# Will this change to a Trainium2 kernel pass its check?

The kernel runs 3 model parts in a row (fnetb, mingru, cerebras) on the 8 cores of one Trainium2 chip. It is written with Tile and Bass and kept as a source tree under src/, which a build step joins into one file. The check builds it, runs it in the instruction-level simulator with the race detector on, and compares the outputs with a reference. The source before the change passes.

## The change

~~~diff
--- a/src/cerebras/heads.py
+++ b/src/cerebras/heads.py
@@ -1,14 +1,13 @@
 from concourse import mybir
 from src.common import ring
 from src.common.ready import nudge
-from src.common.tick import wait, waits
+from src.common.tick import wait
 from src.cerebras.config import Q_BIAS
 IDENTITY = mybir.ActivationFunctionType.Identity
 def of_head(ap, i):
     return ap.rearrange("p (b h) -> p h b", h=3)[:, i]
 def query(core, ready):
     c, mem, order = core, core.mem, list(ready)
-    waits(c.PE, c.second_read)
     w = c.stream.use(*(f"cq{k}" for k in range(3)))
     for i in range(3):
         for k in order:
--- a/src/cerebras/mix.py
+++ b/src/cerebras/mix.py
@@ -1,23 +1,25 @@
 from src.common.tick import wait, waits
-def new(core, spread, valued):
+def new(core, spread):
     c, mem = core, core.mem
     wait(c.PE, c.dve, spread)
-    wait(c.PE, c.act, valued)
+    wait(c.PE, c.act, c.valued)
     for i in range(3):
         to = c.bank[1][:, 0:192].rearrange("p (b h) -> p h b", h=3)[:, i]
         ins = c.PE.matmul(to, lhsT=mem["new_v"][:, 128 * i : 128 * i + 128], rhs=mem["spread"][:, i, :], start=False, stop=i == 2, skip_group_check=True)
     return ins
-def cached(core, ready, add_new):
+def whole(core, ready, spread, receive):
     c, mem, out = core, core.mem, core.bank[1]
     order = [(i, half) for half in (0, 1) for i in (0, 1, 2)] + [(i, half) for i in range(3, 16) for half in (0, 1)]
     for i, half in order:
+        if (i, half) == (10, 0):
+            receive()
         wait(c.PE, c.dve, ready[half])
         waits(c.PE, c.stream.placed[f"value{i}"])
         for q in range(3 * i, 3 * i + 3):
             for s in (2 * half, 2 * half + 1):
                 lhsT, rhs = mem["values"][:, q, 128 * s : 128 * s + 128], mem["weights_t"][:, s, 4 * q : 4 * q + 4]
                 c.PE.matmul(out[:, 4 * q : 4 * q + 4], lhsT=lhsT, rhs=rhs, start=q == s == 0, stop=False, skip_group_check=True)
-    ins = add_new()
+    ins = new(c, spread)
     c.marks["mixed"] = c.pe, c.pe.by(ins)
     wait(c.DVE, *c.pe.now)
     v = c.dve.by(c.DVE.tensor_copy(mem["mix_t"][:], out[:, 0:192]))
--- a/src/cerebras/out.py
+++ b/src/cerebras/out.py
@@ -7,7 +7,7 @@
     wait(c.PE, c.pool, c.sliced)
     c.PE.matmul(out, lhsT=mem["ident"][:], rhs=mem["x_slice"][:], start=True, stop=False)
     c.PE.matmul(out, lhsT=mem["ones"][:], rhs=mem["o_bias"][:], start=False, stop=False)
-    warm(c, 40)
+    warm(c, 12)
     wait(c.PE, *c.links.mix.now)
     for head in range(12):
         g, i = divmod(head, 3)
--- a/src/cerebras/pair.py
+++ b/src/cerebras/pair.py
@@ -11,7 +11,6 @@
     wait(c.DVE, c.pe, k)
     piece = c.bank[3][:, 0:384].rearrange("p (i t) -> p i t", i=3)[:, :, 64:128]
     v = c.dve.by(c.DVE.tensor_copy(mem["k_out"][:].rearrange("p (i t) -> p i t", i=3), piece))
-    wait(c.POOL, *c.links.pair[4].now)
     wait(c.POOL, c.dve, v)
     c.links.to_pair(c.links.keys, c.links.sent, mem["k_in"][:], mem["k_out"][:])
     c.holds(c.dve, mem["k_out"], c.bank[3])
@@ -46,5 +45,5 @@
     ring.done(c, 4, c.act)
     c.holds(c.pe, *c.names("ident", "v_in"), c.bank[4])
     c.holds(c.act, mem["new_v"])
-    return c.act.n
+    c.valued = c.act.n
 
--- a/src/cerebras/plan.py
+++ b/src/cerebras/plan.py
@@ -4,8 +4,8 @@
     "quarter": ("const", 6624, (128, 192), BF),
     "flipped_keys": ("keys", 0, (128, 192, 128), BF), "values": ("values", 0, (128, 48, 512), BF),
     "row_in": ("act", 16896, (128, 768), BF), "rows_in": ("act", 23040, (128, 768), BF), "stat_in": ("act", 39584, (128, 8), F32),
-    "h_half": ("act", 6144, (128, 6, 128), BF), "gained": ("act", 7680, (128, 384), F32), "k_out": ("act", 9216, (128, 192), BF),
-    "k_in": ("act", 9600, (128, 192), BF), "v_out": ("act", 9984, (128, 384), BF), "v_in": ("act", 10752, (64, 384), BF),
+    "h_half": ("act", 10240, (128, 6, 128), BF), "gained": ("act", 1536, (128, 384), F32), "k_out": ("act", 11776, (128, 192), BF),
+    "k_in": ("act", 18432, (128, 192), BF), "v_out": ("act", 23040, (128, 384), BF), "v_in": ("act", 21696, (64, 384), BF),
     "all_mix": ("act", 26112, (128, 8, 192), BF),
     "all_x": ("act", 18432, (128, 8, 102), F32), "x_sent": ("act", 29600, (128, 102), F32), "h_t": ("act", 3072, (128, 12, 64), BF), "q_t": ("act", 4608, (128, 192), BF),
     "k_t": ("act", 4992, (128, 192), BF), "qk": ("act", 5376, (128, 192), F32), "new_v": ("act", 36608, (64, 384), BF),
--- a/src/common/shared.py
+++ b/src/common/shared.py
@@ -4,7 +4,7 @@
     "send": ("act", 12288, (128, 768), BF), "rows": ("act", 13824, (128, 768), BF), "keep": ("act", 15360, (128, 768), BF),
     **{f"recv{e}": ("act", 16896 + 1536 * e, (128, 768), BF) for e in range(4)},
     "stat": ("act", 39424, (128, 8), F32), "raw": ("act", 39456, (128, 12), F32), "spare": ("act", 39520, (128, 8), F32),
-    "recv4": ("act", 19968, (128, 768), BF), "own": ("act", 38528, (128, 2, 128), BF),
+    "recv4": ("act", 33120, (128, 768), BF), "own": ("act", 38528, (128, 2, 128), BF),
     "square_sums": ("act", 39552, (128, 2), F32), "diag": ("act", 13824, (128, 128), BF),
 }
 
--- a/src/plan.py
+++ b/src/plan.py
@@ -28,8 +28,8 @@
     rows.insert(rows.index(down[3]), lambda: core.stream.keep(DEEP))
     deep, shallow = (lambda: core.stream.keep(DEEP)), (lambda: core.stream.keep(DEPTH))
     rows += [*gates[1:3], shallow, *gates[3:], *keys(2, 4), *y, *o, *keys(4, 7), deep, *gated[:2], *early(0, 2), *keys(7, 10), *gated[2:], shallow]
-    rows += [*gated_down, *early(2, 4), deep, *early(4, 8), *keys(10, 14), shallow, *keys(14, 16), *later(8, 12), ("block sent",), *heads[:2], ("rows sent",)]
-    rows += [*heads[2:], *later(12, 16), *dense[:4]]
-    rows += [("mixed",), lambda: core.stream.cut_at(SHORT), *dense[4:7], ("summed",), *dense[7:9], lambda: core.stream.cut_at(RUN), *dense[9:]]
+    rows += [*keys(10, 14), *gated_down, deep, *early(2, 8), shallow, *keys(14, 16), *later(8, 12), ("block sent",), *heads[:2], ("rows sent",)]
+    rows += [*heads[2:], *later(12, 16), *dense[:7]]
+    rows += [("mixed",), lambda: core.stream.cut_at(SHORT), *dense[7:9], ("summed",), lambda: core.stream.cut_at(RUN), *dense[9:]]
     core.stream.list(rows)
 
--- a/src/schedule.py
+++ b/src/schedule.py
@@ -137,19 +137,20 @@
     summed = sums.receive(c, 3)
     rows = c.mem["rows"]
     a, d = sums.copy(c, 0, rows, [n for _, n in summed])
-    c.second = blocks.product(c, 1, counts)
+    c.gated = counts
     wait(c.POOL, *c.links.cast.now)
     wait(c.POOL, c.act, a)
     wait(c.POOL, c.dve, d)
     row_in, stat_in = c.mem["row_in"], c.mem["stat_in"][:, 0:4]
     own, other = (lambda t: lambda r: t[64 * (r % 2) : 64 * (r % 2) + 64]), (lambda t: lambda r: t[64 - 64 * (r % 2) : 128 - 64 * (r % 2)])
-    c.marks["rows sent"] = c.pool, c.links.fan_out(c.links.rows, (row_in[0:64], own(rows[:])))
+    c.links.fan_out(c.links.rows, (row_in[0:64], own(rows[:])))
+    c.marks["rows sent"] = c.pool, c.links.fan_out(c.links.others, (row_in[64:128], other(rows[:])))
     c.stream.pump()
     counted = norm.stats(c, [rows[:, 0:384], rows[:, 384:768]], cerebras.EPS, True, [(c.act, a), (c.dve, d)], quick=True)
     wait(c.POOL, *counted[1])
     stat = c.mem["stat"][:, 0:4]
-    v = c.links.fan_out(c.links.stats, (stat_in[0:64], own(stat)), await_=(c.links.rows, c.links.stats))
-    c.links.fan_out(c.links.others, (row_in[64:128], other(rows[:])), (stat_in[64:128], other(stat)))
+    c.links.fan_out(c.links.stats, (stat_in[0:64], own(stat)))
+    v = c.links.fan_out(c.links.others, (stat_in[64:128], other(stat)), await_=(c.links.rows, c.links.stats))
     c.holds(c.pool, *c.names("rows", "row_in", "stat", "stat_in"))
     c.holds(c.dve, rows)
     return v
@@ -166,8 +167,6 @@
     assert c.keys.n == BANKS
     c.stream.pump()
     normalized = intake.normalize(c, [(c.pool, arrived)], slice(0, 64))
-    a, d = sums.send(c, 4, c.second)
-    c.second_read = [(c.act, a), (c.dve, d)]
     warm(c, 24)
     ready = intake.flip(c, normalized)
     normalized = intake.normalize(c, [c.links.others.now], slice(64, 128))
@@ -177,9 +176,8 @@
     preload(c, F.Exp)
     scores.cached(c, c.keys, q, 0, 48)
     k = heads.key(c, half)
+    pair.send_key(c, k)
     residual(c)
-    pair.send_key(c, k)
-    blocks.second(c)
     scores.cached(c, c.keys, q, 48, 160)
     multiplied = scores.multiply(c, q, pair.receive_key(c))
     scored = scores.cached(c, c.keys, q, 160, 192)
@@ -189,12 +187,15 @@
     shared = lambda: pair.send_value(c, heads.value(c))
     d, a, spread = weights.rows(c, scored, new, shared)
     ready = weights.columns(c, d, a)
-    mixed = mix.cached(c, ready, lambda: mix.new(c, spread, pair.receive_value(c)))
+    mixed = mix.whole(c, ready, spread, lambda: pair.receive_value(c))
     preload(c, F.Sqrt)
     mix.exchange(c, mixed)
     c.stream.pump()
+    a, d = sums.send(c, 4, blocks.product(c, 1, c.gated))
+    c.second_read = [(c.act, a), (c.dve, d)]
 def dense_part(c):
     output.exchange(c, output.project(c))
+    blocks.second(c)
     c.stream.pump()
     c.holds(c.pool, *c.parts[0])
     wait(c.POOL, *c.dve.now)
~~~

## Review

The change moves k_out, k_in, v_out, v_in, h_half, gained and recv4, reorders the stream list, and delays the second block's send. This read is to show how src/schedule.py orders these phases and what the unchanged lines around the edits wait for.

~~~text
$ cat -n src/schedule.py | sed -n '85,164p'
85	    return sums.share(c, e, xt, flipped)
86	def gates_part(c):
87	    mem = c.mem
88	    summed = sums.receive(c, 1)
89	    c.stream.pump()
90	    c.keys.flip("a")
91	    kept = finish.rows(c, norm.stats(c, norm.halves(c), fnetb.EPS, True, summed, quick=True))
92	    c.keys.flip("aaaaaa")
93	    counted = finish.mean_square(c, kept, mingru.EPS)
94	    c.keys.flip("a")
95	    warm(c, 26)
96	    flipped = flip(c, mem["xt1"], [(c.dve, norm.diagonal(c, counted))], mem["keep"], mem["diag"], mingru.GAIN)
97	    c.keys.flip("dddd")
98	    ready = sums.share(c, 1, mem["xt1"], flipped)
99	    send_rows(c, 0, lambda r: mem["keep"][:])
100	    c.holds(c.dve, mem["keep"])
101	    c.holds(c.act, mem["keep"])
102	    preload(c, F.Sigmoid)
103	    gates.forget_and_feed(c, mem["xt1"], 0, ready[0])
104	    begun = sides.begin(c, mem["xt1"])
105	    gates.forget_and_feed(c, mem["xt1"], 1, ready[1])
106	    joined = carry.join(c, scan.ends(c))
107	    sided = sides.end(c, mem["xt1"], begun)
108	    carry.exchange(c, joined)
109	    c.stream.pump()
110	    c.late = Late(c.ACT, c.rank_on_act)
111	    prepared = trail.prepare(c, sided)
112	    c.keys.flip("aaaaaaaa")
113	    received = carry.receive(c)
114	    c.keys.flip("aaaaa")
115	    counts = trail.trail(c, carry.combine(c, received), prepared)
116	    c.stream.pump()
117	    product = lambda s: out.product(c, s, "go", 6, lambda f: (c.dve, counts[s, f]), "out_bias")
118	    sums.send(c, 2, product(1))
119	    preload(c, F.Sqrt)
120	    product(0)
121	def gated_part(c):
122	    mem = c.mem
123	    c.keys.flip("adada")
124	    summed = sums.receive(c, 2)
125	    c.stream.pump()
126	    wait(c.ACT, *c.rows_sent)
127	    ready = turn_over(c, 2, summed, mingru.EPS, False, mem["xt0"], mingru.MLP_GAIN, keep=mem["keep"], idle=16, function=F.Silu)
128	    counts = gated.up(c, mem["xt0"], ready)
129	    preload(c, F.Sqrt)
130	    c.stream.pump()
131	    sums.send(c, 3, blocks.product(c, 0, counts), s=0)
132	    c.marks["block sent"] = c.sum_sent
133	    c.stream.pump()
134	    c.keys.flip("adadadada")
135	    return counts
136	def hand_over(c, counts):
137	    summed = sums.receive(c, 3)
138	    rows = c.mem["rows"]
139	    a, d = sums.copy(c, 0, rows, [n for _, n in summed])
140	    c.second = blocks.product(c, 1, counts)
141	    wait(c.POOL, *c.links.cast.now)
142	    wait(c.POOL, c.act, a)
143	    wait(c.POOL, c.dve, d)
144	    row_in, stat_in = c.mem["row_in"], c.mem["stat_in"][:, 0:4]
145	    own, other = (lambda t: lambda r: t[64 * (r % 2) : 64 * (r % 2) + 64]), (lambda t: lambda r: t[64 - 64 * (r % 2) : 128 - 64 * (r % 2)])
146	    c.marks["rows sent"] = c.pool, c.links.fan_out(c.links.rows, (row_in[0:64], own(rows[:])))
147	    c.stream.pump()
148	    counted = norm.stats(c, [rows[:, 0:384], rows[:, 384:768]], cerebras.EPS, True, [(c.act, a), (c.dve, d)], quick=True)
149	    wait(c.POOL, *counted[1])
150	    stat = c.mem["stat"][:, 0:4]
151	    v = c.links.fan_out(c.links.stats, (stat_in[0:64], own(stat)), await_=(c.links.rows, c.links.stats))
152	    c.links.fan_out(c.links.others, (row_in[64:128], other(rows[:])), (stat_in[64:128], other(stat)))
153	    c.holds(c.pool, *c.names("rows", "row_in", "stat", "stat_in"))
154	    c.holds(c.dve, rows)
155	    return v
156	def residual(c):
157	    x_slice, row_in = c.mem["x_slice"], c.mem["row_in"]
158	    wait(c.POOL, *c.links.others.now)
159	    columns = lambda r, i: row_in[64 * i : 64 * i + 64, 192 * (r % 4) : 192 * (r % 4) + 192]
160	    c.sliced = c.links.put_in_order(c.links.slices, lambda h: x_slice[64 * h : 64 * h + 64, :], columns)
161	    c.holds(c.pool, row_in, x_slice)
162	def attention(c, arrived):
163	    mem = c.mem
164	    c.stream.pump()
~~~

Lines 136 to 161 gave the hand-over and residual order, with blocks.product(c, 1, counts) run before the row sends. What does attention do before and after the edits, and how does dense_part run?

~~~text
$ cat -n src/schedule.py | sed -n '162,240p'
162	def attention(c, arrived):
163	    mem = c.mem
164	    c.stream.pump()
165	    c.keys.flip("adadadada")
166	    assert c.keys.n == BANKS
167	    c.stream.pump()
168	    normalized = intake.normalize(c, [(c.pool, arrived)], slice(0, 64))
169	    a, d = sums.send(c, 4, c.second)
170	    c.second_read = [(c.act, a), (c.dve, d)]
171	    warm(c, 24)
172	    ready = intake.flip(c, normalized)
173	    normalized = intake.normalize(c, [c.links.others.now], slice(64, 128))
174	    warm(c, 6)
175	    q = heads.query(c, ready)
176	    half = intake.flip_others(c, normalized)
177	    preload(c, F.Exp)
178	    scores.cached(c, c.keys, q, 0, 48)
179	    k = heads.key(c, half)
180	    residual(c)
181	    pair.send_key(c, k)
182	    blocks.second(c)
183	    scores.cached(c, c.keys, q, 48, 160)
184	    multiplied = scores.multiply(c, q, pair.receive_key(c))
185	    scored = scores.cached(c, c.keys, q, 160, 192)
186	    new = scores.new(c, multiplied)
187	    c.stream.pump()
188	    scored = scores.copy(c, scored)
189	    shared = lambda: pair.send_value(c, heads.value(c))
190	    d, a, spread = weights.rows(c, scored, new, shared)
191	    ready = weights.columns(c, d, a)
192	    mixed = mix.cached(c, ready, lambda: mix.new(c, spread, pair.receive_value(c)))
193	    preload(c, F.Sqrt)
194	    mix.exchange(c, mixed)
195	    c.stream.pump()
196	def dense_part(c):
197	    output.exchange(c, output.project(c))
198	    c.stream.pump()
199	    c.holds(c.pool, *c.parts[0])
200	    wait(c.POOL, *c.dve.now)
201	    send_rows(c, 1, lambda r: c.mem["keep" if r % 2 else "rows"][:])
202	    warm(c, 90)
203	    ready = widen.flip(c, widen.normalize(c))
204	    preload(c, F.Gelu_apprx_tanh)
205	    warm(c, 12)
206	    dense.exchange(c, dense.shares(c, ready))
207	    c.holds(c.pool, *c.parts[1])
208	    warm(c, 30)
209	    last.finish(c, dense.total(c), c.third)
~~~

The change edits the address table of src/cerebras/plan.py. What are all the entries of that table and their offsets?

~~~text
$ cat -n src/cerebras/plan.py | sed -n '1,60p'
1	from src.common.arena import BF, F32
2	TENSORS = {
3	    "v_bias": ("const", 5440, (1, 384), BF), "o_bias": ("const", 6208, (1, 192), BF), "ones32": ("const", 6592, (128, 1), F32),
4	    "quarter": ("const", 6624, (128, 192), BF),
5	    "flipped_keys": ("keys", 0, (128, 192, 128), BF), "values": ("values", 0, (128, 48, 512), BF),
6	    "row_in": ("act", 16896, (128, 768), BF), "rows_in": ("act", 23040, (128, 768), BF), "stat_in": ("act", 39584, (128, 8), F32),
7	    "h_half": ("act", 6144, (128, 6, 128), BF), "gained": ("act", 7680, (128, 384), F32), "k_out": ("act", 9216, (128, 192), BF),
8	    "k_in": ("act", 9600, (128, 192), BF), "v_out": ("act", 9984, (128, 384), BF), "v_in": ("act", 10752, (64, 384), BF),
9	    "all_mix": ("act", 26112, (128, 8, 192), BF),
10	    "all_x": ("act", 18432, (128, 8, 102), F32), "x_sent": ("act", 29600, (128, 102), F32), "h_t": ("act", 3072, (128, 12, 64), BF), "q_t": ("act", 4608, (128, 192), BF),
11	    "k_t": ("act", 4992, (128, 192), BF), "qk": ("act", 5376, (128, 192), F32), "new_v": ("act", 36608, (64, 384), BF),
12	    "spread": ("act", 37376, (64, 3, 64), BF), "scores": ("act", 0, (128, 192), F32), "weights": ("act", 768, (64, 384), BF),
13	    "fourfold": ("act", 23040, (64, 3, 4, 128), BF), "weights_t": ("act", 34656, (128, 4, 192), BF), "mix_t": ("act", 36192, (128, 192), BF),
14	    "x_own": ("act", 37760, (128, 192), F32), "end_bias": ("act", 30368, (1, 192), BF),
15	    "x_slice": ("act", 30752, (128, 192), BF), "peak": ("act", 31136, (64, 16), F32), "y_own": ("act", 31200, (128, 192), BF),
16	    "wide_rows": ("act", 31584, (128, 1536), BF), "h2_t": ("act", 0, (128, 12, 128), BF), "hidden3": ("act", 3072, (128, 6, 128), BF),
17	    "shares": ("act", 6144, (128, 1536), BF), "came": ("act", 9216, (128, 8, 192), BF),
18	}
19	def by_fours(source):
20	    return source.rearrange("b h s e -> (b h s e)").rearrange("(q p x) -> p q x", p=128, x=512)
21	def keys(ins, first, last):
22	    source = by_fours(ins["cerebras_k_past"])
23	    return [(f"key{i}", source[:, 3 * i : 3 * i + 3, :], (128, 3, 512), 2) for i in range(first, last)]
24	def values(ins, tensor, first, last, key):
25	    source = by_fours(ins["cerebras_v_past"])
26	    return [(f"value{i}", source[:, 3 * i : 3 * i + 3, :], tensor, tensor[:, 3 * i : 3 * i + 3, :], key) for i in range(first, last)]
27	def heads(ins):
28	    chunks = lambda name, c: ins[f"cerebras_w_{name}"].rearrange("(k c p) d -> k p c d", p=128, c=c)
29	    return [(f"c{n}{k}", chunks(n, 2 * u)[k], (128, 2 * u, 384), u) for n, u in (("q", 2), ("k", 1), ("v", 1)) for k in range(3)]
30	def dense(ins):
31	    up = ins["cerebras_w_up"].rearrange("(k c p) d -> k p c d", p=128, c=2)
32	    down = ins["cerebras_w_down"]
33	    rows = [("co", ins["cerebras_w_o"].rearrange("(c p) d -> p c d", p=128), (128, 12, 192), 3)]
34	    return rows + [(f"cu{k}", up[k], (128, 2, 768), 2) for k in range(6)] + [(f"cd{k}", down[128 * k : 128 * k + 128, :], (128, 1536), 2) for k in range(6)]
~~~

The change moves recv4. How does src/common/shared.py place the receive buffers?

~~~text
$ cat -n src/common/shared.py | sed -n '1,60p'
1	from src.common.arena import BF, F32
2	PLAN = {
3	    "xt0": ("act", 0, (128, 2, 6, 128), BF), "xt1": ("act", 3072, (128, 2, 6, 128), BF), "hidden": ("act", 6144, (128, 12, 256), BF),
4	    "send": ("act", 12288, (128, 768), BF), "rows": ("act", 13824, (128, 768), BF), "keep": ("act", 15360, (128, 768), BF),
5	    **{f"recv{e}": ("act", 16896 + 1536 * e, (128, 768), BF) for e in range(4)},
6	    "stat": ("act", 39424, (128, 8), F32), "raw": ("act", 39456, (128, 12), F32), "spare": ("act", 39520, (128, 8), F32),
7	    "recv4": ("act", 19968, (128, 768), BF), "own": ("act", 38528, (128, 2, 128), BF),
8	    "square_sums": ("act", 39552, (128, 2), F32), "diag": ("act", 13824, (128, 128), BF),
9	}
~~~

The dense part runs output.project, output.exchange, then widening, with no blocks.second yet. Which files make up src, where would the blocks, sums and links code be found?

~~~text
$ wc -l src/*
    1 src/NAME
  206 src/build.py
    3 src/cerebras/config.py
   61 src/cerebras/dense.py
   11 src/cerebras/finish.py
   51 src/cerebras/heads.py
   51 src/cerebras/intake.py
   27 src/cerebras/keys.py
   33 src/cerebras/mix.py
   31 src/cerebras/out.py
   49 src/cerebras/pair.py
   34 src/cerebras/plan.py
   11 src/cerebras/prepare.py
   36 src/cerebras/scores.py
   50 src/cerebras/weights.py
   37 src/cerebras/widen.py
   25 src/common/arena.py
   42 src/common/columns.py
   27 src/common/consts.py
   52 src/common/core.py
   94 src/common/exchange.py
   30 src/common/flip.py
   17 src/common/held.py
   76 src/common/norm.py
    7 src/common/project.py
   15 src/common/ready.py
    7 src/common/ring.py
   18 src/common/rsqrt.py
    9 src/common/shared.py
   24 src/common/softmax.py
   94 src/common/stream.py
   45 src/common/sums.py
   21 src/common/tick.py
   19 src/fnetb/angles.py
   16 src/fnetb/columns.py
    3 src/fnetb/config.py
   23 src/fnetb/down.py
   31 src/fnetb/finish.py
   18 src/fnetb/plan.py
   31 src/fnetb/tables.py
   31 src/fnetb/tokens.py
   30 src/fnetb/up.py
   17 src/main.py
   28 src/mingru/blocks.py
   59 src/mingru/carry.py
    4 src/mingru/config.py
   53 src/mingru/gates.py
   17 src/mingru/out.py
   24 src/mingru/plan.py
   18 src/mingru/scan.py
   26 src/mingru/sides.py
   24 src/mingru/trail.py
   29 src/mingru/up.py
   34 src/plan.py
  209 src/schedule.py
 2039 total
~~~

The hidden tensor covers 6144 to 12288 of act (12 * 256 * 2 bytes), and the new h_half (10240) and k_out (11776) lie in it, while blocks.product(c, 1) moves to the end of attention. Which tensor does blocks.product read, and how is it laid out?

~~~text
$ cat -n src/mingru/blocks.py | sed -n '1,28p'
1	from concourse import bass, mybir
2	from src.common import sums
3	from src.common.tick import wait, waits
4	ADD = mybir.AluOpType.add
5	def mark_own(core):
6	    c, own, ident = core, core.mem["own"], core.mem["ident"]
7	    v = c.dve.by(c.DVE.memset(own[:], 0.0))
8	    wait(c.DVE, c.dve, v)
9	    c.dve.by(c.DVE.tensor_copy(own[:].rearrange("p b t -> p (b t)")[:, bass.ds(c.slots[0][0], 128)], ident[:]))
10	    c.holds(c.dve, own, ident)
11	def product(core, b, counts):
12	    c, mem = core, core.mem
13	    w, terms = c.stream.use(*(f"md{k}" for k in range(4))), []
14	    for f in range(8):
15	        rhs = lambda h, f=f: w[f // 2][:, f % 2, 384 * h : 384 * h + 384]
16	        terms.append((mem["hidden"][:, f, 128 * b : 128 * b + 128], rhs, (c.dve, counts[f // 2, 1])))
17	    terms.append((mem["own"][:, b, :], lambda h: mem["keep"][:, 384 * h : 384 * h + 384], c.owned))
18	    done = sums.product(c, b, terms)
19	    c.holds(c.pe, *c.names("hidden", "own", "keep"))
20	    if b:
21	        c.stream.free(*(f"md{k}" for k in range(4)))
22	    return done
23	def second(core):
24	    c, mem = core, core.mem
25	    wait(c.DVE, *c.links.pair[4].now)
26	    waits(c.DVE, c.second_read)
27	    c.dve.by(c.DVE.tensor_tensor(mem["keep"][:], mem["send"][:], mem["recv4"][:], op=ADD))
28	    c.holds(c.dve, *c.names("keep", "send", "recv4"))
~~~

Of hidden, blocks.product reads f below 8, so bytes 6144 to 10240 only. The list of src files gave src/common/sums.py, which holds send and receive. On which engines does send copy, which buffer does it fill, which waits stand before it, and which links does it use for e=4?

~~~text
$ cat -n src/common/sums.py | sed -n '1,45p'
1	from src.common.tick import wait
2	def product(core, s, terms):
3	    c, counts = core, []
4	    for h in (0, 1):
5	        for i, (lhsT, rhs, ready) in enumerate(terms):
6	            if ready:
7	                wait(c.PE, *ready)
8	            ins = c.PE.matmul(c.bank[2 * s + h][:, 0:384], lhsT=lhsT, rhs=rhs(h), start=i == 0, stop=i == len(terms) - 1)
9	        counts.append(c.pe.by(ins))
10	    c.holds(c.pe, c.bank[2 * s], c.bank[2 * s + 1])
11	    return counts
12	def copy(core, s, out, counts):
13	    c = core
14	    wait(c.ACT, c.pe, counts[0])
15	    a = c.act.by(c.ACT.copy(out[:, 0:384], c.bank[2 * s][:, 0:384]))
16	    wait(c.DVE, c.pe, counts[1])
17	    d = c.dve.by(c.DVE.tensor_copy(out[:, 384:768], c.bank[2 * s + 1][:, 0:384]))
18	    c.holds(c.act, out, c.bank[2 * s])
19	    c.holds(c.dve, out, c.bank[2 * s + 1])
20	    return a, d
21	def send(core, e, counts, s=1):
22	    c, out, into = core, core.mem["send"], core.mem[f"recv{e}"]
23	    for eng in (c.ACT, c.DVE):
24	        wait(eng, *c.links.sent.now)
25	    a, d = copy(c, s, out, counts)
26	    wait(c.POOL, c.act, a)
27	    wait(c.POOL, c.dve, d)
28	    c.sum_sent = c.pool, c.links.to_pair(c.links.pair[e], c.links.sent, into[:], out[:])
29	    c.holds(c.pool, into, out)
30	    return a, d
31	def receive(core, e):
32	    c, counts, came = core, [], core.mem[f"recv{e}"]
33	    wait(c.PE, *c.links.pair[e].now)
34	    for h in (0, 1):
35	        ins = c.PE.matmul(c.bank[h][:, 0:384], lhsT=c.mem["ident"][:], rhs=came[:, 384 * h : 384 * h + 384], start=False, stop=True, skip_group_check=True)
36	        counts.append((c.pe, c.pe.by(ins)))
37	    c.holds(c.pe, came, c.mem["ident"], c.bank[0], c.bank[1])
38	    return counts
39	def share(core, e, xt, ready):
40	    c = core
41	    for tick, n in ready:
42	        wait(c.POOL, tick, n)
43	    c.links.to_pair(c.links.shared[e], c.links.lent, xt[:, 1], xt[:, 0])
44	    c.holds(c.pool, xt)
45	    return [ready, [c.links.shared[e].now]]
~~~

The list of src files gave src/common/exchange.py at 94 lines. How do fan_out and to_pair count semaphores, and what does await_ mean?

~~~text
$ cat -n src/common/exchange.py | sed -n '1,80p'
1	from concourse.libnrt import PhysicalAddress
2	from concourse.replica_groups import get_dma_mask_from_physical, logical_to_physical_core_id
3	from src.common.tick import Tick, wait
4	ARMS = 128
5	def route(arm, rank):
6	    there = PhysicalAddress.from_phys(logical_to_physical_core_id(arm.logical - arm.logical % 8 + rank))
7	    return dict(pid=there.pnc, routing_id=there.rid, dma_engine_mask=get_dma_mask_from_physical(arm.pa.phys, there.phys))
8	def engines(to):
9	    return bin(to["dma_engine_mask"]).count("1")
10	def share_out(arm, rank):
11	    to, narrow = route(arm, rank), min(route(arm, r)["dma_engine_mask"] for r in range(8))
12	    if to["dma_engine_mask"] != narrow:
13	        to["dma_engine_mask"] &= ~narrow
14	    assert engines(to) == 8, to
15	    return to
16	class Links:
17	    def __init__(self, core):
18	        tick = lambda name: Tick(core.tc, name, fresh=True)
19	        self.core = core
20	        self.sent, self.lent, self.cast, self.read = (tick(n) for n in ("sent", "lent", "cast", "read"))
21	        self.pair, self.shared = ([tick(f"{n}{e}") for e in range(k)] for n, k in (("pair", 5), ("shared", 3)))
22	        self.ends, self.mix, self.x = (tick(n) for n in ("ends_in", "mix_in", "x_in"))
23	        self.shares = tick("shares_in")
24	        self.rows, self.stats, self.slices = (tick(n) for n in ("rows_in", "stats_in", "slices_in"))
25	        self.others, self.keys, self.news = (tick(n) for n in ("others_in", "keys_in", "news_in"))
26	        self.hello = tick("hello")
27	        self.root = [tick(f"root{i}") for i in range(3)]
28	        self.reads = dict.fromkeys(range(8), 0)
29	        self.waited = dict.fromkeys(range(8), 0)
30	    def to_pair(self, arrived, read, theirs, mine):
31	        c = self.core
32	        for arm in c.POOL.switch_core_id(n=ARMS):
33	            c.POOL.remote_dma(theirs, mine, arrived.sem, read.sem, **route(arm, arm.logical % 8 ^ 1))
34	        arrived.arrives(16)
35	        read.arrives(16)
36	        return c.pool.by(c.POOL.nop())
37	    def gather(self, arrived, theirs, mine, settle=True, pattern="R p f -> S p R f"):
38	        c, G = self.core, self.core.POOL
39	        G.remote_dma_broadcast_einops(theirs, mine, arrived.sem, self.cast.sem, repeat=pattern)
40	        self.cast.arrives(G.remote_dma_broadcast_local_sem_inc)
41	        arrived.arrives(16)
42	        if settle:
43	            wait(G, *self.cast.now)
44	        c.pool.by(G.nop())
45	    def deal(self, arrived, theirs, mine):
46	        c, G = self.core, self.core.POOL
47	        G.remote_dma_broadcast_einops(theirs, mine, arrived.sem, self.cast.sem, rearrange="R p (S f) -> S p R f")
48	        self.cast.arrives(G.remote_dma_broadcast_local_sem_inc)
49	        arrived.arrives(16)
50	        wait(G, *self.cast.now)
51	        c.pool.by(G.nop())
52	    def arms(self, send, landed=None, settle=True):
53	        c, after = self.core, dict(self.reads)
54	        for arm in c.POOL.switch_core_id(n=ARMS):
55	            rank = arm.logical % 8
56	            after[rank] = self.reads[rank] + send(arm, rank)
57	            if landed:
58	                if settle and after[rank] > self.waited[rank]:
59	                    c.POOL.wait_ge(self.read.sem, after[rank])
60	                landed(rank)
61	        self.reads = after
62	        if landed and settle:
63	            self.waited = dict(after)
64	        return c.pool.by(c.POOL.nop())
65	    def transfer(self, arm, rank, arrived, theirs, mine, by=route):
66	        to = by(arm, rank)
67	        self.core.POOL.remote_dma(theirs, mine, arrived.sem, self.read.sem, **to)
68	        return engines(to)
69	    def fan_out(self, arrived, *pieces, await_=()):
70	        G, transfer = self.core.POOL, self.transfer
71	        def send(arm, rank):
72	            to = range(rank, 8, 2) if rank < 2 else ()
73	            return sum(transfer(arm, r, arrived, theirs, mine(r), share_out) for theirs, mine in pieces for r in to)
74	        def landed(rank):
75	            for tick in await_:
76	                G.wait_ge(tick.sem, 8)
77	        arrived.arrives(8 * len(pieces))
78	        return self.arms(send, landed if await_ else None, settle=False)
79	    def put_in_order(self, arrived, theirs, mine):
80	        send = lambda arm, rank: sum(self.transfer(arm, rank, arrived, theirs(rank % 2 ^ i), mine(rank, i)) for i in (0, 1))
~~~

In src/cerebras/mix.py, what waits precede the end of whole and what does exchange issue?

~~~text
$ cat -n src/cerebras/mix.py | sed -n '1,33p'
1	from src.common.tick import wait, waits
2	def new(core, spread, valued):
3	    c, mem = core, core.mem
4	    wait(c.PE, c.dve, spread)
5	    wait(c.PE, c.act, valued)
6	    for i in range(3):
7	        to = c.bank[1][:, 0:192].rearrange("p (b h) -> p h b", h=3)[:, i]
8	        ins = c.PE.matmul(to, lhsT=mem["new_v"][:, 128 * i : 128 * i + 128], rhs=mem["spread"][:, i, :], start=False, stop=i == 2, skip_group_check=True)
9	    return ins
10	def cached(core, ready, add_new):
11	    c, mem, out = core, core.mem, core.bank[1]
12	    order = [(i, half) for half in (0, 1) for i in (0, 1, 2)] + [(i, half) for i in range(3, 16) for half in (0, 1)]
13	    for i, half in order:
14	        wait(c.PE, c.dve, ready[half])
15	        waits(c.PE, c.stream.placed[f"value{i}"])
16	        for q in range(3 * i, 3 * i + 3):
17	            for s in (2 * half, 2 * half + 1):
18	                lhsT, rhs = mem["values"][:, q, 128 * s : 128 * s + 128], mem["weights_t"][:, s, 4 * q : 4 * q + 4]
19	                c.PE.matmul(out[:, 4 * q : 4 * q + 4], lhsT=lhsT, rhs=rhs, start=q == s == 0, stop=False, skip_group_check=True)
20	    ins = add_new()
21	    c.marks["mixed"] = c.pe, c.pe.by(ins)
22	    wait(c.DVE, *c.pe.now)
23	    v = c.dve.by(c.DVE.tensor_copy(mem["mix_t"][:], out[:, 0:192]))
24	    c.holds(c.pe, *c.names("new_v", "spread", "values", "weights_t"), out)
25	    c.holds(c.dve, mem["mix_t"], out)
26	    return v
27	def exchange(core, mixed):
28	    c, mem = core, core.mem
29	    waits(c.POOL, [c.links.sent.now, c.links.lent.now])
30	    wait(c.POOL, *c.links.ends.now)
31	    wait(c.POOL, c.dve, mixed)
32	    c.links.gather(c.links.mix, mem["all_mix"][:], mem["mix_t"][:], settle=False)
33	    c.holds(c.pool, mem["mix_t"], mem["all_mix"])
~~~

Recv4 at 33120 to 34656 is the second half of wide_rows (31584 to 34656). In src/cerebras/widen.py, which engine writes wide_rows, after which waits?

~~~text
$ cat -n src/cerebras/widen.py | sed -n '1,37p'
1	from src.common import norm
2	from src.common.arena import BF
3	from src.common.flip import gained
4	from src.common.tick import wait
5	from src.cerebras.config import EPS, MLP_BIAS, MLP_GAIN
6	def normalize(core):
7	    c, mem, x, rows = core, core.mem, core.mem["all_x"], core.mem["wide_rows"]
8	    for eng in (c.DVE, c.ACT):
9	        wait(eng, *c.links.x.now)
10	    ready = norm.aggregate(c, x[:, :, 96:102], EPS, True, quick=True)
11	    wait(c.ACT, *ready[1])
12	    wait(c.DVE, *ready[0])
13	    ready = []
14	    for j, (scale, tick) in enumerate([(norm.on_dve, c.dve)] * 3 + [(norm.on_act, c.act)]):
15	        to = rows[:, 384 * j : 384 * j + 384].rearrange("p (r d) -> p r d", r=2)
16	        ready.append((tick, scale(c, to, x[:, 2 * j : 2 * j + 2, 0:96].bitcast(BF), True)))
17	    for tick in (c.dve, c.act):
18	        c.holds(tick, x, rows, mem["stat"])
19	    return ready
20	def flip(core, ready):
21	    c, mem, flipped, came = core, core.mem, {}, {}
22	    for j in (0, 3, 1, 2):
23	        wait(c.PE, *ready[j])
24	        for i in range(3):
25	            at = 384 * j + 128 * i
26	            ins = c.PE.matmul(c.bank[j][:, 128 * i : 128 * i + 128], lhsT=mem["wide_rows"][:, at : at + 128], rhs=mem["ident"][:], start=True, stop=True)
27	        flipped[j] = c.pe.by(ins)
28	    for j in (0, 3, 1, 2):
29	        eng, tick = (c.ACT, c.act) if j >= 2 else (c.DVE, c.dve)
30	        wait(eng, c.pe, flipped[j])
31	        for i in range(3):
32	            k = 3 * j + i
33	            ins = gained(c, j >= 2, mem["h2_t"][:, k, :], c.bank[j][:, 128 * i : 128 * i + 128], c.columns.col(MLP_GAIN, k), c.columns.col(MLP_BIAS, k))
34	            came[k] = (tick, tick.by(ins))
35	        c.holds(tick, mem["h2_t"], mem["cols"], c.bank[j])
36	    c.holds(c.pe, *c.names("wide_rows", "ident"), *c.bank[0:4])
37	    return {k: came[k] for pair in zip((9, 10, 11, 6, 7, 8), range(6)) for k in pair}
~~~

Widen line 16 with j = 3 writes wide_rows on ACT inside recv4, guarded by ready[1] of norm.aggregate. Mix.exchange waited for sent, and the late send(4) now follows it. Where across src are sent and second_read waited on or drained?

~~~text
$ grep -rnE '\bsent\b|second_read|\.valued|\.gated\b|fresh|links\.read|\.owned|clear|finish\(|\.free\[' src
src/schedule.py:48:    c.owned = c.dve.now
src/schedule.py:132:    c.marks["block sent"] = c.sum_sent
src/schedule.py:146:    c.marks["rows sent"] = c.pool, c.links.fan_out(c.links.rows, (row_in[0:64], own(rows[:])))
src/schedule.py:170:    c.second_read = [(c.act, a), (c.dve, d)]
src/schedule.py:209:    last.finish(c, dense.total(c), c.third)
src/common/sums.py:24:        wait(eng, *c.links.sent.now)
src/common/sums.py:28:    c.sum_sent = c.pool, c.links.to_pair(c.links.pair[e], c.links.sent, into[:], out[:])
src/common/stream.py:60:        self.placed[row[0]] = self.fly(row[3], row[1], row[2], c.free[row[4]])
src/common/tick.py:2:    def __init__(self, tc, name, fresh=False):
src/common/tick.py:3:        self.sem = tc.alloc_semaphore(name, fresh=fresh)
src/common/exchange.py:18:        tick = lambda name: Tick(core.tc, name, fresh=True)
src/common/exchange.py:20:        self.sent, self.lent, self.cast, self.read = (tick(n) for n in ("sent", "lent", "cast", "read"))
src/fnetb/tokens.py:30:    c.free["values, first half"] = [c.pe.now]
src/plan.py:31:    rows += [*gated_down, *early(2, 4), deep, *early(4, 8), *keys(10, 14), shallow, *keys(14, 16), *later(8, 12), ("block sent",), *heads[:2], ("rows sent",)]
src/mingru/trail.py:23:    c.free["values, second half"] = [c.dve.now]
src/mingru/blocks.py:17:    terms.append((mem["own"][:, b, :], lambda h: mem["keep"][:, 384 * h : 384 * h + 384], c.owned))
src/mingru/blocks.py:26:    waits(c.DVE, c.second_read)
src/mingru/carry.py:24:    c.cleared = c.dve.by(c.DVE.memset(mem["steps_t"][:, 0, :], 0.0))
src/mingru/carry.py:32:    wait(c.ACT, c.dve, c.cleared)
src/cerebras/mix.py:29:    waits(c.POOL, [c.links.sent.now, c.links.lent.now])
src/cerebras/finish.py:4:def finish(core, summed, gather):
src/cerebras/heads.py:11:    waits(c.PE, c.second_read)
src/cerebras/pair.py:16:    c.links.to_pair(c.links.keys, c.links.sent, mem["k_in"][:], mem["k_out"][:])
src/cerebras/pair.py:36:    c.links.to_pair(c.links.news, c.links.sent, mem["v_in"][:], mem["v_out"][64:128, :])
~~~

That search lists the waits on sent. For ACT's write into wide_rows, which ticks does norm.aggregate return in ready[1] and which engine produced the statistic?

~~~text
$ cat -n src/common/norm.py | sed -n '1,76p'
1	from concourse import mybir
2	from src.common.consts import EPS
3	from src.common.rsqrt import rsqrt
4	from src.common.tick import wait
5	A = mybir.AluOpType
6	IDENTITY, SQRT = mybir.ActivationFunctionType.Identity, mybir.ActivationFunctionType.Sqrt
7	def halves(core):
8	    return [core.bank[h][:, 0:384] for h in (0, 1)]
9	def stats(core, pieces, eps, centred, ready=(), keep=None, of="", quick=False):
10	    c, raw = core, core.mem["raw" + of]
11	    for i in (0, 1):
12	        if ready:
13	            wait(c.DVE, *ready[i])
14	        if keep is not None:
15	            if i:
16	                wait(c.DVE, c.act, a)
17	            wait(c.ACT, *((c.dve, v) if i else ready[1]))
18	            a = c.act.by(c.ACT.copy(keep[:, 384 * (1 - i) : 384 * (1 - i) + 384], pieces[1 - i]))
19	        v = c.dve.by(c.DVE.bn_stats(raw[:, 6 * i : 6 * i + 6], pieces[i]))
20	    if keep is not None:
21	        c.holds(c.act, keep)
22	        c.kept = a
23	    wait(c.DVE, c.dve, v)
24	    c.holds(c.dve, raw)
25	    return aggregate(c, raw[:], eps, centred, of, quick)
26	def aggregate(core, raw, eps, centred, of="", quick=False):
27	    c, st = core, core.mem["stat" + of]
28	    v = c.dve.by(c.DVE.bn_aggr(st[:, 0:2], raw))
29	    wait(c.DVE, c.dve, v)
30	    if not centred:
31	        v = c.dve.by(c.DVE.scalar_tensor_tensor(st[:, 1:2], st[:, 0:1], st[:, 0:1], st[:, 1:2], op0=A.mult, op1=A.add))
32	        wait(c.DVE, c.dve, v)
33	    if quick:
34	        return quick_root(c, v, eps, centred, of)
35	    v = rsqrt(c, st[:, 1:2], eps, st)
36	    if centred:
37	        wait(c.DVE, c.dve, v)
38	        v = c.dve.by(c.DVE.tensor_scalar(st[:, 3:4], st[:, 0:1], st[:, 2:3], -1.0, op0=A.mult, op1=A.mult))
39	    c.holds(c.dve, st)
40	    return (c.dve, v), (c.dve, v)
41	def quick_root(core, v, eps, centred, of=""):
42	    c, st, i = core, core.mem["stat" + of], EPS.index(eps)
43	    wait(c.ACT, c.dve, v)
44	    a = c.act.by(c.ACT.activation(st[:, 4:5], st[:, 1:2], SQRT, bias=c.mem["eps"][:, i : i + 1], scale=1.0))
45	    wait(c.DVE, c.act, a)
46	    v = n = c.dve.by(c.DVE.reciprocal(st[:, 2:3], st[:, 4:5]))
47	    if centred:
48	        wait(c.DVE, c.dve, v)
49	        n = c.dve.by(c.DVE.tensor_scalar(st[:, 3:4], st[:, 0:1], st[:, 2:3], -1.0, op0=A.mult, op1=A.mult))
50	    c.holds(c.dve, st)
51	    c.holds(c.act, st, c.mem["eps"])
52	    return (c.dve, v), (c.dve, n)
53	def on_dve(core, out, piece, centred, of=""):
54	    c, st = core, core.mem["stat" + of]
55	    if centred:
56	        return c.dve.by(c.DVE.tensor_scalar(out, piece, st[:, 0:1], st[:, 2:3], op0=A.subtract, op1=A.mult))
57	    return c.dve.by(c.DVE.tensor_scalar(out, piece, st[:, 2:3], None, op0=A.mult))
58	def on_act(core, out, piece, centred, of=""):
59	    c, st = core, core.mem["stat" + of]
60	    return c.act.by(c.ACT.activation(out, piece, IDENTITY, bias=st[:, 3:4] if centred else 0.0, scale=st[:, 2:3]))
61	def diagonal(core, ready):
62	    c, st, diag = core, core.mem["stat"], core.mem["diag"]
63	    wait(c.DVE, *ready[0])
64	    v = c.dve.by(c.DVE.tensor_scalar(diag[:], c.mem["ident"][:], st[:, 2:3], None, op0=A.mult))
65	    c.holds(c.dve, st, diag, c.mem["ident"])
66	    return v
67	def scale(core, pieces, centred, ready, of=""):
68	    c, st, rows, n = core, core.mem["stat" + of], core.mem["rows" + of], pieces[0].shape[1]
69	    wait(c.ACT, *ready[1])
70	    wait(c.DVE, *ready[0])
71	    wait(c.DVE, c.act, c.kept)
72	    a = on_act(c, rows[:, n:768], pieces[1], centred, of)
73	    d = on_dve(c, rows[:, 0:n], pieces[0], centred, of)
74	    c.holds(c.dve, st, rows)
75	    c.holds(c.act, st, rows)
76	    return d, a
~~~

Norm lines 43 to 52 put DVE's bn_aggr ahead of ACT's write. The search shows sent waited at sums.py 24 and mix.py 29 only, so no wait on sent follows send(4)'s increment of it. Does the changed kernel pass, or does the unwaited sent increment of send(4) count as a race?

## Verdict

1. The change delays product(1), send(4) and second, moves tiles, splits the others fan-out and reorders loads.
2. Bytes: product reads hidden f below 8, 6144 to 10240 (blocks.py 14-16); h_half starts at 10240, k_out at 11776. Recv4's bytes in wide_rows are written by DVE (j = 2) and ACT (j = 3), both after DVE statistics that follow second (widen.py 14-16, norm.py 28, 43-52). Closed.
3. Others: two pieces of 8 make 16, the total that attention and residual wait for. Closed.
4. Sent: mix.exchange formerly drained sent after keys, news and send(4) (mix.py 29). Send(4) now follows it. The whole-src search shows sums.py 24 and mix.py 29 as the waits on sent, both before that increment, so no later wait orders it. Lent is drained at the same line. Whether the detector orders that increment through the peer's pair[4] was not read; this stays open.
5. The open sent increment weighs most: likely a semaphore race.

Forecast: semaphore race.

## The check

~~~text
tile_stack_fnetb_mingru_cerebras.py: 53 modules, 1888 lines
E   concourse.bass_interp.WorkerRaceCondition: Worker process crashed during simulation: 2 (exit code 1), 3 (exit code 1), 4 (exit code 1), 5 (exit code 1), 6 (exit code 1), 7 (exit code 1), 8 (exit code 1)
E   Worker 2 raised bass_rust.SemaphoreRace: Pool (I-11877) clears semaphore 125:sent from 112 to 0 but is not ordered after these increments of it, which may then land after it:
E     Pool (I-8280) (incremented it to 112)
E   (The other workers' errors are in this exception's `raised`, and on stderr.)
1 failed
~~~

## Finding the cause

The check names semaphore 125:sent, cleared by Pool from 112 while its last increment to 112 is unordered, which confirms the open point of send(4). Do the other workers' messages in check.log name the same semaphore only, or others such as pair4?

~~~text
$ grep -rnE 'SemaphoreRace|RaceCondition|clears semaphore|incremented it' check.log
29:bass_rust.SemaphoreRace: Pool (I-11877) clears semaphore 125:sent from 112 to 0 but is not ordered after these increments of it, which may then land after it:
44:bass_rust.SemaphoreRace: Pool (I-11877) clears semaphore 125:sent from 112 to 0 but is not ordered after these increments of it, which may then land after it:
59:bass_rust.SemaphoreRace: Pool (I-11877) clears semaphore 125:sent from 112 to 0 but is not ordered after these increments of it, which may then land after it:
74:bass_rust.SemaphoreRace: Pool (I-11877) clears semaphore 125:sent from 112 to 0 but is not ordered after these increments of it, which may then land after it:
89:bass_rust.SemaphoreRace: Pool (I-11877) clears semaphore 125:sent from 112 to 0 but is not ordered after these increments of it, which may then land after it:
104:bass_rust.SemaphoreRace: Pool (I-11877) clears semaphore 125:sent from 112 to 0 but is not ordered after these increments of it, which may then land after it:
119:bass_rust.SemaphoreRace: Pool (I-11877) clears semaphore 125:sent from 112 to 0 but is not ordered after these increments of it, which may then land after it:
134:E   concourse.bass_interp.WorkerRaceCondition: Worker process crashed during simulation: 2 (exit code 1), 3 (exit code 1), 4 (exit code 1), 5 (exit code 1), 6 (exit code 1), 7 (exit code 1), 8 (exit code 1)
135:E   Worker 2 raised bass_rust.SemaphoreRace: Pool (I-11877) clears semaphore 125:sent from 112 to 0 but is not ordered after these increments of it, which may then land after it:
136:E     Pool (I-8280) (incremented it to 112)
~~~

Each printed race names 125:sent alone, with 112 as the last count. A Pool wait for that total after send(4) would likely order the clear. How does wait in src/common/tick.py emit a wait?

~~~text
$ cat -n src/common/tick.py | sed -n '1,21p'
1	class Tick:
2	    def __init__(self, tc, name, fresh=False):
3	        self.sem = tc.alloc_semaphore(name, fresh=fresh)
4	        self.name, self.n, self.base, self.seen = name, 0, 0, {}
5	    def by(self, ins, k=1):
6	        ins.then_inc(self.sem, k)
7	        self.n += k
8	        return self.n
9	    def arrives(self, k):
10	        self.n += k
11	        return self.n
12	    @property
13	    def now(self):
14	        return self, self.n
15	def wait(eng, tick, value):
16	    if value > max(tick.base, tick.seen.get(id(eng), 0)):
17	        eng.wait_ge(tick.sem, value - tick.base)
18	        tick.seen[id(eng)] = value
19	def waits(eng, pairs):
20	    for tick, value in pairs:
21	        wait(eng, tick, value)
~~~

Tick lines 13 to 18 emit wait_ge on the given engine where the total was not yet seen there. Does a Pool wait for sent's total, placed in blocks.second after output.exchange, order the increment with the clear?

The detector names Pool's clear of 125:sent from 112 as unordered after the increment to 112. Seven to_pair transfers raise sent by 16 each (exchange.py 30-36): the sums for e = 0 to 4, the key and the value, 7 * 16 = 112. Before the change send(4) ran ahead of the gather in mix.exchange, whose Pool wait on sent (mix.py 29) covered the whole total. The change puts sums.send(c, 4, ...) at the end of attention, after mix.exchange, so Pool there waits for 96 and the last 16 land with no wait behind them. The failing version already had DVE's wait for pair[4] in blocks.second, and the race was raised all the same. Pool then clears sent at close with no order after it.

~~~diff
--- a/src/mingru/blocks.py
+++ b/src/mingru/blocks.py
@@ -24,6 +24,7 @@
     c, mem = core, core.mem
     wait(c.DVE, *c.links.pair[4].now)
     waits(c.DVE, c.second_read)
+    wait(c.POOL, *c.links.sent.now)
     c.dve.by(c.DVE.tensor_tensor(mem["keep"][:], mem["send"][:], mem["recv4"][:], op=ADD))
     c.holds(c.dve, *c.names("keep", "send", "recv4"))
 
~~~

The check likely passes. Pool waits in blocks.second, after the gather of output.exchange, for sent to reach 112, so the clear at close is ordered after the last increment. No other semaphore was named in check.log.

~~~text
tile_stack_fnetb_mingru_cerebras.py: 53 modules, 1889 lines
Relative error of output 0 in the simulator: 3.646e-03
Relative error of output 1 in the simulator: 6.559e-03
Relative error of output 2 in the simulator: 7.595e-03
1 passed
~~~

## Why

The change moves sums.send(c, 4, ...) in src/schedule.py behind mix.exchange. Its to_pair raises sent by 16, as do those of the other four sums, the key and the value, so seven sends bring it to 112. Pool's last wait on sent, in exchange of src/cerebras/mix.py, then covers only the first six, 96. The run raised SemaphoreRace: Pool clears 125:sent from 112 without order after the increment to 112. The patch adds one line, a Pool wait for the whole total of sent in second of src/mingru/blocks.py, and the check passed.

In these runs the clear of sent held where a Pool wait for its full total followed the last to_pair on it, and failed where that to_pair came after Pool's last wait on it.

Read before the verdict: src/schedule.py:85-164, src/schedule.py:162-240, src/cerebras/plan.py:1-60, src/common/shared.py:1-60, src/mingru/blocks.py:1-28, src/common/sums.py:1-45, src/common/exchange.py:1-80, src/cerebras/mix.py:1-33, src/cerebras/widen.py:1-37, src/common/norm.py:1-76.
